# Will this change to a Trainium2 kernel pass its check?

The kernel runs 3 model parts in a row (w2v, aftf, olmo1) on the 8 cores of one Trainium2 chip. It is written with Tile and Bass and kept as a source tree under src/, which a build step joins into one file. The check builds it, runs it in the instruction-level simulator with the race detector on, and compares the outputs with a reference. The source before the change passes.

## The change

~~~diff
--- a/src/aftf/load.py
+++ b/src/aftf/load.py
@@ -1,17 +1,16 @@
 from src.aftf.config import BA, BK, BM, BQ, BUP, BV, GA, GM
 from src.common.stream import blocked, folded
 def vectors(K):
-    nc, i, s = K.nc, K.ins, K.A["vec2_b"]
+    i, t, loads = K.ins, K.A["vec2_b"], []
     for name, c, n in (("g_a", GA, 8), ("b_a", BA, 8), ("b_q", BQ, 1), ("b_k", BK, 1), ("b_v", BV, 1), ("g_m", GM, 8), ("b_m", BM, 8)):
-        nc.sync.dma_start(out=s[:, c : c + n], in_=i["aftf_" + name][:].rearrange("(p k) -> p k", k=n))
-    nc.sync.dma_start(out=s[:, BUP : BUP + 4], in_=i["aftf_b_mup"][:].rearrange("(j p) -> p j", p=128), allow_slow_non_contiguous=True)
-    nc.sync.dma_start(out=K.A["bkrow"][:, :], in_=i["aftf_b_k"][:].unsqueeze(0))
+        loads.append((t, t[:, c : c + n], i["aftf_" + name][:].rearrange("(p k) -> p k", k=n)))
+    loads.append((t, t[:, BUP : BUP + 4], i["aftf_b_mup"][:].rearrange("(j p) -> p j", p=128), "by elements"))
+    loads.append((K.A["bkrow"], K.A["bkrow"][:, :], i["aftf_b_k"][:].unsqueeze(0)))
+    for n, src in (("bo2", "b_o"), ("bd2", "b_mdown")):
+        loads.append((K.A[n], K.A[n][:, :], i["aftf_" + src][:].unsqueeze(0).broadcast_to([64, 1024])))
+    return loads
 def cast(K):
     K.nc.gpsimd.tensor_copy(K.A["vec2"][:, 0:39], K.A["vec2_b"][:, 0:39])
-def biases(K):
-    nc, i = K.nc, K.ins
-    nc.sync.dma_start(out=K.A["bo2"][:, :], in_=i["aftf_b_o"][:].unsqueeze(0).broadcast_to([64, 1024]))
-    nc.sync.dma_start(out=K.A["bd2"][:, :], in_=i["aftf_b_mdown"][:].unsqueeze(0).broadcast_to([64, 1024]))
 def positions(K):
     return [blocked(K, "pos", "aftf_pos")]
 def early(K):
--- a/src/common/arena.py
+++ b/src/common/arena.py
@@ -17,7 +17,7 @@
         check(plan)
         base = nc.lookup_mloc(slab).addr
         self.t = {n: nc.alloc_sbuf_tensor_at(n, list(s), t, offset=base + o) for n, (o, s, t, _, _) in plan.items()}
-        for name, shape in (("y0_root", [1280, 1024]), ("y1_root", [512, 1024]), ("y2_root", [256, 2048])):
+        for name, shape in (("y0_root", [1280, 1024]), ("y1_root", [512, 1024]), ("y2_root0", [256, 1536]), ("y2_root1", [256, 512])):
             self.t[name] = nc.dram_tensor(name, shape, BF16)
         self.pair = [nc.alloc_psum_tensor(f"pair{i}", [128, 2, 512], F32) for i in range(PAIRS)]
     def __getitem__(self, name):
--- a/src/common/stores.py
+++ b/src/common/stores.py
@@ -5,8 +5,11 @@
         return [(rows(dst, first, step, 32 * rank, 32), src[32 * h : 32 * h + 32, :]) for h, (first, step) in enumerate(stripes)]
     exchange.to_root(K, dst, parts)
 def send_rows(K, dst, src):
-    exchange.to_root(K, dst, lambda rank: [(dst[32 * rank : 32 * rank + 32, :], src[:, :])])
-def store(K, out, src):
+    exchange.to_root(K, dst, lambda rank: [(dst[32 * rank : 32 * rank + 32, :], src)])
+def store(K, *moves):
     with K.tc.If(K.rank == 0):
-        K.nc.sync.dma_start(out=K.outs[out][:, :], in_=src[:, :])
+        for dst, src in moves:
+            K.nc.sync.dma_start(out=dst, in_=src)
+def stripe_moves(K, src, stripes):
+    return [(rows(K.outs[0], first, step, 0, 256), rows(src, first, step, 0, 256)) for first, step in stripes]
 
--- a/src/common/stream.py
+++ b/src/common/stream.py
@@ -6,13 +6,13 @@
         self.turn = 0
     def put(self, K, s, loads, *marks):
         s.sp.wait(*marks)
-        for tensor, dst, src in loads:
+        for tensor, dst, src, *slow in loads:
             sem = self.ring[self.turn % RING]
             n = s.loads.get(sem.num, 0)
             if self.turn >= RING:
                 K.nc.sync.wait_ge(sem, n)
             s.loads[sem.num] = n + 16
-            K.nc.sync.dma_start(out=dst, in_=src).then_inc(sem, 16)
+            K.nc.sync.dma_start(out=dst, in_=src, allow_slow_non_contiguous=bool(slow)).then_inc(sem, 16)
             s.done.setdefault((sem, n + 16), []).append(whole(tensor))
             self.turn += 1
     def issue(self, K, name, loads):
--- a/src/olmo1/load.py
+++ b/src/olmo1/load.py
@@ -1,6 +1,6 @@
 def vectors(K):
-    nc, s = K.nc, K.A["vec3_b"]
-    nc.sync.dma_start(out=s[:, :].rearrange("p (h k) -> p h k", h=2), in_=K.ins["olmo1_g_m"][:].rearrange("(h p k) -> p h k", h=2, k=8))
+    t = K.A["vec3_b"]
+    return [(t, t[:, :].rearrange("p (h k) -> p h k", h=2), K.ins["olmo1_g_m"][:].rearrange("(h p k) -> p h k", h=2, k=8))]
 def cast(K):
     K.nc.gpsimd.tensor_copy(K.A["vec3"][:, :], K.A["vec3_b"][:, :])
 def gate_up(K, *names):
--- a/src/schedule.py
+++ b/src/schedule.py
@@ -37,13 +37,10 @@
         load.biases(K)
         load.cast(K, 16, 39)
         near.weigh(K)
-        qkv.run(K, 0)
+        qkv.run(K, 0, load.second(K) + olmo1_load.vectors(K) + olmo1_load.gate_up(K, "up00", "up01"))
         load.residual(K)
-        qkv.run(K, 1, load.second(K) + olmo1_load.gate_up(K, "up00", "up01", "gate00"))
+        qkv.run(K, 1, olmo1_load.gate_up(K, "gate00"))
         load_(K, "olmo1_0", olmo1_load.gate_up(K, "gate01"))
-        aftf_load.vectors(K)
-        olmo1_load.vectors(K)
-        aftf_load.biases(K)
         both = attend.Attend(K, (w2v.A, w2v.B))
         attend.steps(K, both, 12)
         scatter(K, "mixA_d", "mixA_s")
@@ -56,18 +53,16 @@
         attend.steps(K, both, 4)
         fold = olmo1_fold.Fold(K, 0)
         olmo1_fold.steps(K, fold, 10)
-        mlp.run(K, A, range(4), loads=aftf_load.early(K))
+        mlp.run(K, A, range(4), loads=aftf_load.vectors(K) + aftf_load.early(K))
         mlp.run(K, A, downs=range(4), beside=fold, every=2)
         scatter(K, "pA_d0", "pA_s0")
         mlp.run(K, A, downs=range(4, 8), beside=fold, every=2)
         pA = scatter(K, "pA_d1", "pA_s1", later=True)
         attend.steps(K, both, 5)
-        olmo1_fold.steps(K, fold)
         pA()
         scatter(K, "mixB_d", "mixB_s")
         aftf_load.cast(K)
     with exchange.round_of(K, 6, "x1_d", "hB_d", "mix2_d", "h2_d0", "h2_d1", "y0_root"):
-        load_(K, "olmo1_1", olmo1_load.gate_up(K, "up10", "up11"))
         finish.run(K, A, ("stg2", 0))
         enter.run(K, a["yA"])
         project.matmuls(K, B)
@@ -78,12 +73,12 @@
         x1()
         gather(K, "hB_d", "hB_s")
         near.flip(K)
+        olmo1_fold.steps(K, fold)
+        warm.run(K, 40)
+        mix.run(K, aftf_load.late(K) + olmo1_load.gate_up(K, "up10", "up11"))
+        scatter(K, "mix2_d", "mix2_s")
         fold = olmo1_fold.Fold(K, 1)
-        olmo1_fold.steps(K, fold, 4)
-        warm.run(K, 40)
-        mix.run(K, aftf_load.late(K))
-        scatter(K, "mix2_d", "mix2_s")
-        olmo1_fold.steps(K, fold, 4)
+        olmo1_fold.steps(K, fold, 8)
         mlp.run(K, B, (0, 1))
         load_(K, "olmo1_2", olmo1_load.gate_up(K, "gate10", "gate11"))
         project.matmuls(K, P)
@@ -93,7 +88,7 @@
             project.columns(K, p)
             gather(K, p.hd, p.h)
         stores.send_stripes(K, a["y0_root"], w2v.A.stripes, a["yA"])
-        olmo1_fold.steps(K, fold, 4)
+        olmo1_fold.steps(K, fold, 7)
         mlp.run(K, B, (3,), (0, 1))
     with exchange.round_of(K, 5, "p2_0_d0", "p2_0_d1", "z3_d", "pB_d0", "pB_d1"):
         mlp.run(K, C, range(4), range(4), loads=olmo1_load.down(K, "dn00", "dn01"))
@@ -115,27 +110,29 @@
         scatter(K, "pB_d0", "pB_s0")
         scatter(K, "pB_d1", "pB_s1")
     load_(K, "olmo1_3", olmo1_load.down(K, "dn10", "dn11"))
-    with exchange.round_of(K, 9, "p2_1_d0", "p2_1_d1", "y0_root", "y1_root", "y2_root", *(f"p3_d{c}" for c in range(4))):
+    with exchange.round_of(K, 10, "p2_1_d0", "p2_1_d1", "y0_root", "y1_root", "y2_root0", "y2_root1", *(f"p3_d{c}" for c in range(4))):
         scatter(K, "p2_1_d0", "p2_1_s0")
         scatter(K, "p2_1_d1", "p2_1_s1")
         for q in range(4):
             gateup.quarter(K, q)
-        for c in range(2):
-            down.part(K, c)
-            scatter(K, f"p3_d{c}", f"p3_s{c}")
+        stores.store(K, *stores.stripe_moves(K, a["y0_root"], w2v.A.stripes))
         finish.run(K, B)
         stores.send_stripes(K, a["y0_root"], w2v.B.stripes, a["yB"])
-        for c in range(2, 4):
-            down.part(K, c)
-            scatter(K, f"p3_d{c}", f"p3_s{c}")
         finish.run(K, D)
         stores.send_stripes(K, a["y1_root"], ((0, 1), (256, 1)), a["y2"])
         for c in range(4):
+            down.part(K, c)
+            scatter(K, f"p3_d{c}", f"p3_s{c}")
+            if c == 2:
+                stores.store(K, *stores.stripe_moves(K, a["y0_root"], w2v.B.stripes), (K.outs[1][:, :], a["y1_root"][:, :]))
+                down.total(K, 0)
+        for c in range(1, 4):
             down.total(K, c)
-        stores.send_rows(K, a["y2_root"], a["y3"])
-    stores.store(K, 0, a["y0_root"])
-    stores.store(K, 1, a["y1_root"])
-    stores.store(K, 2, a["y2_root"])
+            if c > 1:
+                stores.send_rows(K, a[f"y2_root{c - 2}"], a["y3"][:, (0, 1536)[c - 2] : (1536, 2048)[c - 2]])
+    for c in range(2):
+        cols = slice((0, 1536)[c], (1536, 2048)[c])
+        stores.store(K, (K.outs[2][:, cols], a[f"y2_root{c}"][:, :]))
 def gather(K, dst, src, later=False):
     return exchange.gather(K, K.A[dst][:, :, :], K.A[src][:, :, :], later)
 def scatter(K, dst, src, later=False):
--- a/src/w2v/qkv.py
+++ b/src/w2v/qkv.py
@@ -12,9 +12,10 @@
     vec, kT, v = a["vec1"], a["kT"], a["v"]
     with section(K, f"qkv{b}") as s:
         vT = biased(K, s, a["vT"], 0, a.pair[0], BV, s.pe.tick(columns(K, a.pair[0], "wv1", b)))
-        K.stream.put(K, s, loads, vT)
         biased(K, s, kT, BLOCK * b, a.pair[1], BK, s.pe.tick(columns(K, a.pair[1], "wk1", b)))
-        queries(K, s, b, s.pe.tick(columns(K, a.pair[2], "wq1", b)))
+        full = s.pe.tick(columns(K, a.pair[2], "wq1", b))
+        K.stream.put(K, s, loads, full)
+        queries(K, s, b, full)
         s.pe.wait(vT)
         ps = a.half(6)[:, 0:640]
         for t in range(5):
~~~

## Review

The change moves loads, splits y2_root in two and stores the outputs in parts. What does the schedule issue before and between the moved loads and folds, up to line 80?

~~~text
$ cat -n src/schedule.py | sed -n '1,80p'
1	from src.aftf import enter, mix, near
2	from src.aftf import groups as aftf_groups
3	from src.aftf import load as aftf_load
4	from src.aftf import plan as aftf_plan
5	from src.common import arena, consts, exchange, finish, mlp, project, stores, warm
6	from src.common.context import Kernel
7	from src.olmo1 import down, gateup
8	from src.olmo1 import enter as olmo1_enter
9	from src.olmo1 import fold as olmo1_fold
10	from src.olmo1 import load as olmo1_load
11	from src.olmo1 import plan as olmo1_plan
12	from src.w2v import attend, load, qkv
13	from src.w2v import enter as w2v_enter
14	from src.w2v import config as w2v
15	from src.w2v import plan as w2v_plan
16	from src.w2v.groups import GROUP
17	PLAN = {**consts.PLAN, **w2v_plan.PLAN, **aftf_plan.PLAN, **olmo1_plan.PLAN}
18	def run(tc, ins, outs):
19	    nc = tc.nc
20	    with nc.sbuf_tensor("arena", [128, arena.SIZE // 4], arena.F32) as slab:
21	        K = Kernel(tc, ins, outs, arena.Arena(nc, slab, PLAN))
22	        with tc.manual_schedule():
23	            stages(K)
24	def stages(K):
25	    a, load_ = K.A, K.stream.issue
26	    A, B, (C, D), P = GROUP["A"], GROUP["B"], aftf_groups.STRIPES, aftf_groups.PROJECT
27	    load_(K, "first", load.first(K))
28	    K.read_rank()
29	    load.norm_vectors(K)
30	    consts.make(K)
31	    load_(K, "heads", load.entered(K) + load.heads(K) + aftf_load.positions(K) + load.kept(K))
32	    load.other_vectors(K)
33	    with exchange.round_of(K, 6, "h0_1", "mixA_d", "mixB_d", "hA_d", "pA_d0", "pA_d1"):
34	        load.cast(K, 0, 16)
35	        w2v_enter.run(K)
36	        gather(K, "h0_1", "h0_s")
37	        load.biases(K)
38	        load.cast(K, 16, 39)
39	        near.weigh(K)
40	        qkv.run(K, 0)
41	        load.residual(K)
42	        qkv.run(K, 1, load.second(K) + olmo1_load.gate_up(K, "up00", "up01", "gate00"))
43	        load_(K, "olmo1_0", olmo1_load.gate_up(K, "gate01"))
44	        aftf_load.vectors(K)
45	        olmo1_load.vectors(K)
46	        aftf_load.biases(K)
47	        both = attend.Attend(K, (w2v.A, w2v.B))
48	        attend.steps(K, both, 12)
49	        scatter(K, "mixA_d", "mixA_s")
50	        olmo1_load.cast(K)
51	        attend.steps(K, both, 4)
52	        project.matmuls(K, A)
53	        project.norm(K, A)
54	        project.columns(K, A)
55	        gather(K, "hA_d", "hA_s")
56	        attend.steps(K, both, 4)
57	        fold = olmo1_fold.Fold(K, 0)
58	        olmo1_fold.steps(K, fold, 10)
59	        mlp.run(K, A, range(4), loads=aftf_load.early(K))
60	        mlp.run(K, A, downs=range(4), beside=fold, every=2)
61	        scatter(K, "pA_d0", "pA_s0")
62	        mlp.run(K, A, downs=range(4, 8), beside=fold, every=2)
63	        pA = scatter(K, "pA_d1", "pA_s1", later=True)
64	        attend.steps(K, both, 5)
65	        olmo1_fold.steps(K, fold)
66	        pA()
67	        scatter(K, "mixB_d", "mixB_s")
68	        aftf_load.cast(K)
69	    with exchange.round_of(K, 6, "x1_d", "hB_d", "mix2_d", "h2_d0", "h2_d1", "y0_root"):
70	        load_(K, "olmo1_1", olmo1_load.gate_up(K, "up10", "up11"))
71	        finish.run(K, A, ("stg2", 0))
72	        enter.run(K, a["yA"])
73	        project.matmuls(K, B)
74	        project.columns(K, aftf_groups.ENTER)
75	        x1 = gather(K, "x1_d", "x1_s", later=True)
76	        project.norm(K, B)
77	        project.columns(K, B)
78	        x1()
79	        gather(K, "hB_d", "hB_s")
80	        near.flip(K)
~~~

Which folds, rounds, sends and stores follow line 80 of the schedule?

~~~text
$ cat -n src/schedule.py | sed -n '81,142p'
81	        fold = olmo1_fold.Fold(K, 1)
82	        olmo1_fold.steps(K, fold, 4)
83	        warm.run(K, 40)
84	        mix.run(K, aftf_load.late(K))
85	        scatter(K, "mix2_d", "mix2_s")
86	        olmo1_fold.steps(K, fold, 4)
87	        mlp.run(K, B, (0, 1))
88	        load_(K, "olmo1_2", olmo1_load.gate_up(K, "gate10", "gate11"))
89	        project.matmuls(K, P)
90	        project.norm(K, P)
91	        mlp.run(K, B, (2,))
92	        for p in (C, D):
93	            project.columns(K, p)
94	            gather(K, p.hd, p.h)
95	        stores.send_stripes(K, a["y0_root"], w2v.A.stripes, a["yA"])
96	        olmo1_fold.steps(K, fold, 4)
97	        mlp.run(K, B, (3,), (0, 1))
98	    with exchange.round_of(K, 5, "p2_0_d0", "p2_0_d1", "z3_d", "pB_d0", "pB_d1"):
99	        mlp.run(K, C, range(4), range(4), loads=olmo1_load.down(K, "dn00", "dn01"))
100	        scatter(K, "p2_0_d0", "p2_0_s0")
101	        mlp.run(K, C, downs=range(4, 8))
102	        scatter(K, "p2_0_d1", "p2_0_s1")
103	        mlp.run(K, B, downs=(2, 3, 4), beside=fold, every=2)
104	        finish.run(K, C, ("stg2", 2))
105	        olmo1_enter.run(K, a["y2"])
106	        mlp.run(K, B, downs=(5, 6))
107	        olmo1_enter.columns(K)
108	        z3 = gather(K, "z3_d", "z3_s", later=True)
109	        mlp.run(K, B, downs=(7,))
110	        mlp.run(K, D, range(4))
111	        down.residual(K)
112	        olmo1_fold.steps(K, fold)
113	        mlp.run(K, D, downs=range(8))
114	        z3()
115	        scatter(K, "pB_d0", "pB_s0")
116	        scatter(K, "pB_d1", "pB_s1")
117	    load_(K, "olmo1_3", olmo1_load.down(K, "dn10", "dn11"))
118	    with exchange.round_of(K, 9, "p2_1_d0", "p2_1_d1", "y0_root", "y1_root", "y2_root", *(f"p3_d{c}" for c in range(4))):
119	        scatter(K, "p2_1_d0", "p2_1_s0")
120	        scatter(K, "p2_1_d1", "p2_1_s1")
121	        for q in range(4):
122	            gateup.quarter(K, q)
123	        for c in range(2):
124	            down.part(K, c)
125	            scatter(K, f"p3_d{c}", f"p3_s{c}")
126	        finish.run(K, B)
127	        stores.send_stripes(K, a["y0_root"], w2v.B.stripes, a["yB"])
128	        for c in range(2, 4):
129	            down.part(K, c)
130	            scatter(K, f"p3_d{c}", f"p3_s{c}")
131	        finish.run(K, D)
132	        stores.send_stripes(K, a["y1_root"], ((0, 1), (256, 1)), a["y2"])
133	        for c in range(4):
134	            down.total(K, c)
135	        stores.send_rows(K, a["y2_root"], a["y3"])
136	    stores.store(K, 0, a["y0_root"])
137	    stores.store(K, 1, a["y1_root"])
138	    stores.store(K, 2, a["y2_root"])
139	def gather(K, dst, src, later=False):
140	    return exchange.gather(K, K.A[dst][:, :, :], K.A[src][:, :, :], later)
141	def scatter(K, dst, src, later=False):
142	    return exchange.scatter(K, K.A[dst][:, :, :], K.A[src][:, :, :], later)
~~~

The schedule shows that the new early stores at line 123 read y0_root inside the last round, before its close, and that the load of up10 and up11 moves from line 70 into mix.run at line 84. How does src/common/exchange.py count and wait for a round?

~~~text
$ cat -n src/common/exchange.py | sed -n '1,40p'
1	from contextlib import contextmanager
2	from concourse import mybir
3	from concourse.replica_groups import get_cc_xor_peer_info
4	from src.common.section import whole
5	from src.common.types import CORES, GROUPS
6	@contextmanager
7	def round_of(K, transfers, *filled):
8	    outs = [whole(K.A[n]) for n in filled]
9	    with K.tc.collective(replica_groups=GROUPS, shared_outs=outs, sems=transfers) as cc:
10	        K.round = (cc, iter(cc.sems))
11	        yield
12	        assert next(K.round[1], None) is None, "the round has transfers left"
13	def send(K, dst, src, later, **how):
14	    cc, sems = K.round
15	    arrived = next(sems)
16	    with K.nc.named_scope("send_" + src.tensor.name):
17	        inc = cc.remote_dma_broadcast_einops(dst, src, remote_sem=arrived, **how)
18	        if later:
19	            return lambda: cc.wait_inc(arrived, inc, acquire=[dst], block_collective=True)
20	        cc.wait_inc(arrived, inc, acquire=[dst])
21	def gather(K, dst, src, later=False):
22	    flat = src if len(src.shape) == 2 else src.rearrange("p k t -> p (k t)")
23	    return send(K, dst, flat, later, repeat="R p c -> S p R c")
24	def scatter(K, dst, src, later=False):
25	    return send(K, dst, src, later, rearrange="R p S c -> S p R c")
26	def to_root(K, dst, parts):
27	    cc, sems = K.round
28	    arrived = next(sems)
29	    for place, src in parts(0):
30	        K.nc.sync.dma_start(out=place, in_=src)
31	    for arm in K.tc.SwitchCoreId([mybir.EngineType.Pool], n=128):
32	        rank = arm.logical % CORES
33	        if rank:
34	            peer = get_cc_xor_peer_info(arm.logical, rank)
35	            for place, src in parts(rank):
36	                cc.remote_dma(place, src, remote_sem=arrived, pid=peer.peer_pid, routing_id=peer.peer_routing_id, dma_engine_mask=peer.peer_dma_mask)
37	        else:
38	            masks = [get_cc_xor_peer_info(arm.logical + r, r).peer_dma_mask for r in range(1, CORES)]
39	            cc.wait_entry_barrier(synchronizes=[whole(dst)])
40	            cc.wait_inc(arrived, len(parts(0)) * sum(m.bit_count() for m in masks), acquire=[whole(dst)])
~~~

The stream put of the change hands its marks to a section object, s. How does src/common/section.py, which line 4 of src/common/exchange.py imports, turn the marks into waits and hand the done entries to Tile?

~~~text
$ cat -n src/common/section.py | sed -n '1,40p'
1	from contextlib import contextmanager
2	ENGINES = ("tensor", "scalar", "vector", "gpsimd")
3	def whole(t):
4	    return t[tuple(slice(None) for _ in t.shape)]
5	class Clock:
6	    def __init__(self, section, engine, sem):
7	        self.section, self.engine, self.sem, self.n, self.seen = section, engine, sem, 0, {}
8	    def tick(self, step):
9	        step.then_inc(self.sem, 1)
10	        self.n += 1
11	        return self, self.n
12	    def wait(self, *marks):
13	        for clock, n in marks:
14	            if clock.section is self.section and self.seen.get(clock, 0) < n:
15	                self.seen[clock] = n
16	                self.engine.wait_ge(clock.sem, n)
17	class Section:
18	    def __init__(self, nc, sems, done):
19	        self.done, self.at_end, self.loads = done, {}, {}
20	        self.sp = Clock(self, nc.sync, None)
21	        self.clocks = [Clock(self, getattr(nc, e), sem) for e, sem in zip(ENGINES, sems)]
22	        self.pe, self.act, self.dve, self.pool = self.clocks
23	    def free(self, mark, *tensors):
24	        self.done.setdefault((mark[0].sem, mark[1]), []).extend(map(whole, tensors))
25	    def last(self, clock, *tensors):
26	        for t in tensors:
27	            self.at_end[clock, t.name] = t
28	    def close(self):
29	        for (clock, _), t in self.at_end.items():
30	            self.free((clock, clock.n), t)
31	        for c in self.clocks:
32	            if c.n:
33	                self.done.setdefault((c.sem, c.n), [])
34	@contextmanager
35	def section(K, name):
36	    done = {}
37	    with K.nc.named_scope(name), K.tc.tile_critical(name=name, done=done):
38	        s = Section(K.nc, K.sems, done)
39	        yield s
40	        s.close()
~~~

The change moves the loads in src/w2v/qkv.py behind the query matmuls, with full as the mark instead of vT. Which tensors and marks does the section of src/w2v/qkv.py use?

~~~text
$ cat -n src/w2v/qkv.py | sed -n '1,48p'
1	from src.common.section import section
2	from src.common.types import ACTF, ALU
3	from src.w2v.config import BLOCK
4	from src.w2v.load import BK, BQ, BV
5	def parts(K, b, k):
6	    h = K.A[f"h0_{b}"]
7	    if b == 0:
8	        return h[:, k, 0:512], h[:, k, 512:640]
9	    return h[:, :, 80 * k : 80 * k + 64], h[:, :, 80 * k + 64 : 80 * k + 80]
10	def run(K, b, loads=()):
11	    nc, a = K.nc, K.A
12	    vec, kT, v = a["vec1"], a["kT"], a["v"]
13	    with section(K, f"qkv{b}") as s:
14	        vT = biased(K, s, a["vT"], 0, a.pair[0], BV, s.pe.tick(columns(K, a.pair[0], "wv1", b)))
15	        K.stream.put(K, s, loads, vT)
16	        biased(K, s, kT, BLOCK * b, a.pair[1], BK, s.pe.tick(columns(K, a.pair[1], "wk1", b)))
17	        queries(K, s, b, s.pe.tick(columns(K, a.pair[2], "wq1", b)))
18	        s.pe.wait(vT)
19	        ps = a.half(6)[:, 0:640]
20	        for t in range(5):
21	            step = nc.tensor.transpose(ps[:, 128 * t : 128 * t + 128], a["vT"][:, 128 * t : 128 * t + 128], a["ident"][:, :])
22	        s.act.wait(s.pe.tick(step))
23	        s.act.tick(nc.scalar.copy(v[:, 5 * b : 5 * b + 5, :], ps.rearrange("p (t f) -> p t f", t=5)))
24	        s.last(s.pe, a[f"h0_{b}"], a["wk1"], a["wq1"], a["wv1"], a["vT"], a["ident"])
25	        s.last(s.act, kT, v, vec, a.pair[0], a.pair[1], a.pair[3])
26	        s.last(s.dve, a["qA"], a["qB"], vec, a.pair[2])
27	def columns(K, ps, w, b):
28	    nc, a = K.nc, K.A
29	    for half, n in ((0, 512), (1, 128)):
30	        for k in range(8):
31	            step = nc.tensor.matmul(ps[:, half, 0:n], lhsT=a[w][:, k, :], rhs=parts(K, b, k)[half], start=k == 0, stop=k == 7)
32	    return step
33	def biased(K, s, out, c0, ps, bias, full):
34	    s.act.wait(full)
35	    for half, c, n in ((0, c0, 512), (1, c0 + 512, 128)):
36	        step = K.nc.scalar.activation(out=out[:, c : c + n], in_=ps[:, half, 0:n], func=ACTF.Identity, bias=K.A["vec1"][:, bias : bias + 1])
37	    return s.act.tick(step)
38	def queries(K, s, b, full):
39	    a, ps, bq = K.A, K.A.pair[2], K.A["vec1"][:, BQ : BQ + 1]
40	    if b == 0:
41	        moves = [(g, c, bank, odd, n, 2) for g, odd in (("qA", 1), ("qB", 0)) for c, bank, n in ((0, 0, 256), (256, 1, 64))]
42	    else:
43	        moves = [("qA", 320, 0, 1, 192, 2), ("qB", 320, 0, 0, 192, 2), ("qB", 512, 0, 384, 128, 1), ("qB", 640, 1, 0, 128, 1)]
44	    s.dve.wait(full)
45	    for g, c, bank, c0, n, by in moves:
46	        src = ps[:, bank, c0 : c0 + n] if by == 1 else ps[:, bank, 0 : 2 * n].rearrange("p (n two) -> p n two", two=2)[:, :, c0]
47	        step = K.nc.vector.tensor_scalar(out=a[g][:, c : c + n], in0=src, scalar1=bq, scalar2=0.125, op0=ALU.add, op1=ALU.mult)
48	    s.dve.tick(step)
~~~

The placement of the SBUF tensors is in the plans that src/schedule.py joins at line 17. Where does src/w2v/plan.py place its tensors, and which of them share bytes with tensors that the change now loads earlier or later?

~~~text
$ cat -n src/w2v/plan.py | sed -n '1,53p'
1	from src.common.types import BF16, F32
2	KB = 1024
3	PLAN = {
4	    **{f"xt{t}": ((46 + 2 * t) * KB, (128, 1024), BF16, 0, 0) for t in range(5)},
5	    "xe1": (56 * KB, (80, 1024), BF16, 0, 0),
6	    "h0_s": (58 * KB, (128, 8, 80), BF16, 0, 1),
7	    "h0_0": (0, (128, 8, 640), BF16, 0, 1),
8	    "h0_1": (10 * KB, (128, 8, 640), BF16, 0, 1),
9	    "wq1": (121 * KB, (128, 8, 128), BF16, 0, 1),
10	    "wk1": (123 * KB, (128, 8, 128), BF16, 0, 1),
11	    "wv1": (125 * KB, (128, 8, 128), BF16, 0, 1),
12	    "vT": (190 * KB, (128, 640), BF16, 1, 1),
13	    "qA": (135 * KB, (128, 512), BF16, 1, 6),
14	    "qB": (136 * KB, (128, 768), BF16, 1, 6),
15	    "kT": (137 * KB + 512, (128, 1280), BF16, 1, 6),
16	    "v": (140 * KB, (128, 10, 128), BF16, 1, 6),
17	    "p0": (142 * KB + 512, (128, 640), BF16, 2, 6),
18	    "p1": (142 * KB + 1792, (128, 640), BF16, 2, 6),
19	    "p2": (142 * KB + 3072, (128, 640), BF16, 2, 6),
20	    "p3": (142 * KB + 4352, (128, 640), BF16, 2, 6),
21	    **{f"pT{i}": ((181 * KB, 147 * KB + 512)[i // 2] + 4480 * (i % 2), (128, 5, 448), BF16, 2, 6) for i in range(4)},
22	    "wo1": (70 * KB, (128, 8, 1024), BF16, 0, 7),
23	    "wup1": (86 * KB, (128, 8, 512), BF16, 0, 9),
24	    "wdn1": (94 * KB, (128, 4, 1024), BF16, 0, 11),
25	    "xA": (102 * KB, (64, 1024), F32, 0, 8),
26	    "xB": (106 * KB, (96, 1024), F32, 0, 13),
27	    "xAb": (110 * KB, (64, 1024), BF16, 0, 1),
28	    "xBb": (112 * KB, (96, 1024), BF16, 0, 1),
29	    "mixA_s": (114 * KB, (128, 8, 64), BF16, 2, 4),
30	    "mixA_d": (115 * KB, (128, 8, 64), BF16, 0, 4),
31	    "mixB_s": (116 * KB, (128, 8, 96), BF16, 3, 7),
32	    "mixB_d": (117 * KB + 512, (128, 8, 96), BF16, 0, 7),
33	    "hA_s": (121 * KB, (128, 8, 64), BF16, 4, 6),
34	    "hB_s": (122 * KB, (128, 8, 96), BF16, 7, 9),
35	    "hA_d": (127 * KB, (128, 8, 512), BF16, 0, 6),
36	    "hB_d": (143 * KB, (128, 8, 768), BF16, 7, 9),
37	    "hidA": (159 * KB, (128, 4, 512), BF16, 6, 6),
38	    "hidB": (159 * KB, (128, 4, 768), BF16, 9, 11),
39	    **{f"pA_s{h}": (165 * KB + 4096 * h, (128, 8, 256), BF16, 6, 8) for h in range(2)},
40	    **{f"pA_d{h}": (173 * KB + 4096 * h, (128, 8, 256), BF16, 0, 8) for h in range(2)},
41	    **{f"pB_s{h}": (181 * KB + 6144 * h, (128, 8, 384), BF16, 11, 13) for h in range(2)},
42	    **{f"pB_d{h}": (143 * KB + 6144 * h, (128, 8, 384), BF16, 11, 13) for h in range(2)},
43	    "yA": (193 * KB, (64, 1024), BF16, 8, 10),
44	    "yB": (195 * KB, (96, 1024), BF16, 13, 14),
45	    "vec1_b": (199 * KB, (128, 40), BF16, 0, 1),
46	    "vec1": (197 * KB, (128, 40), F32, 0, 13),
47	    "bo1": (66 * KB, (96, 1024), BF16, 0, 1),
48	    "bd1": (68 * KB, (96, 1024), BF16, 0, 13),
49	    "st1": (62 * KB + 512, (128, 6, 16), F32, 0, 1),
50	    "stg1": (197 * KB + 768, (128, 2, 16), F32, 4, 13),
51	    "att1": (63 * KB, (128, 20, 4), F32, 2, 6),
52	    "zg": (64 * KB, (96, 1024), BF16, 4, 7),
53	}
~~~

The joined plan at line 17 of src/schedule.py also holds the olmo1 tensors. Where does src/olmo1/plan.py place vec3_b, the up and gate weights, the fold results and y3?

~~~text
$ cat -n src/olmo1/plan.py | sed -n '1,24p'
1	from src.common.types import BF16, F32
2	KB = 1024
3	AT = {"gate00": 0, "gate01": 8, "up00": 46, "up01": 54, "gate10": 16, "gate11": 54, "up10": 8, "up11": 54}
4	SPAN = {"gate00": (2, 15), "up00": (2, 15), "gate01": (2, 8), "up01": (2, 8), "gate10": (11, 16), "up10": (9, 16), "gate11": (13, 15), "up11": (9, 12)}
5	DOWN = {"dn00": (70, 13), "dn01": (78, 13), "dn10": (165, 16), "dn11": (26, 16)}
6	PLAN = {
7	    **{n: (o * KB, (128, 8, 512), BF16, *SPAN[n]) for n, o in AT.items()},
8	    **{n: (o * KB, (128, 2, 2048), BF16, since, 17) for n, (o, since) in DOWN.items()},
9	    **{f"ft0{i}": ((16 + i) * KB, (128, 512), BF16, 6, 8) for i in range(3)},
10	    **{f"ft1{i}": ((102 + i) * KB, (128, 512), BF16, 9, 15) for i in range(3)},
11	    "z3_s": (67 * KB, (128, 8, 32), BF16, 15, 16),
12	    "z3_d": (135 * KB, (128, 8, 256), BF16, 11, 16),
13	    **{f"hid3_s{q}": ((62 + q) * KB, (128, 2, 256), BF16, 16, 17) for q in range(4)},
14	    "sg0": (193 * KB, (128, 256), F32, 16, 16),
15	    "sg1": (194 * KB, (128, 256), F32, 16, 16),
16	    "y1T": (66 * KB, (128, 256), BF16, 15, 17),
17	    **{f"p3_s{ch}": ((102, 104, 114, 116)[ch] * KB, (128, 8, 128), BF16, 17, 17) for ch in range(4)},
18	    **{f"p3_d{ch}": ((127 + 2 * ch) * KB, (128, 8, 128), BF16, 16, 17) for ch in range(4)},
19	    **{f"y3T{ch}": (67 * KB + 512 + 256 * (ch % 2), (128, 128), BF16, 17, 17) for ch in range(2)},
20	    **{f"y3T{ch}": (66 * KB + 512 + 256 * (ch % 2), (128, 128), BF16, 17, 17) for ch in (2, 3)},
21	    "y3": (121 * KB, (32, 2048), BF16, 17, 17),
22	    "vec3": (197 * KB + 320, (128, 16), F32, 0, 15),
23	    "vec3_b": (197 * KB + 384, (128, 16), BF16, 0, 5),
24	}
~~~

The plans place up00 to up01 over xt0 to xt4, xe1 and h0_s, and up10 and up11 over gate01 and up01. The hazards are PSUM held by a fold now paused, load semaphore counts, the bytes under moved loads, y0_root read in an open round, and inc counts of split roots. Which PSUM and tensors does src/olmo1/fold.py use?

~~~text
$ cat -n src/olmo1/fold.py | sed -n '1,35p'
1	from src.common.section import section
2	from src.common.types import ALU
3	class Fold:
4	    def __init__(self, K, c):
5	        self.K, self.c, self.i, self.scaled, self.added = K, c, 0, [], []
6	        self.todo = [(w, k) for w in ("up", "gate") for k in range(8)]
7	    def into(self, s, _):
8	        self.s = s
9	    def step(self):
10	        if self.i < len(self.todo):
11	            self.scaled.append(self.scale(*self.todo[self.i]))
12	        if 0 < self.i <= len(self.todo):
13	            self.add(*self.todo[self.i - 1])
14	        self.i += 1
15	    def scale(self, w, k):
16	        s, a, nc = self.s, self.K.A, self.K.nc
17	        high, g, t = a[f"{w}{self.c}1"], a["vec3"], a[f"ft{self.c}{self.i % 3}"]
18	        s.last(s.dve, high, g, t)
19	        s.dve.wait(*self.added[-2:-1])
20	        return s.dve.tick(nc.vector.tensor_scalar(out=t[:, :], in0=high[:, k, :], scalar1=g[:, 8 + k : 9 + k], scalar2=None, op0=ALU.mult))
21	    def add(self, w, k):
22	        s, a, nc = self.s, self.K.A, self.K.nc
23	        low, g, t = a[f"{w}{self.c}0"], a["vec3"], a[f"ft{self.c}{(self.i - 1) % 3}"]
24	        s.dve.wait(self.scaled[self.i - 1])
25	        s.last(s.dve, low, g, t)
26	        self.added.append(s.dve.tick(nc.vector.scalar_tensor_tensor(out=low[:, k, :], in0=low[:, k, :], scalar=g[:, k : k + 1], in1=t[:, :], op0=ALU.mult, op1=ALU.add)))
27	def steps(K, fold, n=None):
28	    left = len(fold.todo) + 1 - fold.i
29	    n = left if n is None else min(n, left)
30	    if not n:
31	        return
32	    with section(K, f"fold{fold.c}{fold.i}") as s:
33	        fold.into(s, None)
34	        for _ in range(n):
35	            fold.step()
~~~

The schedule gives the vectors and the two broadcast biases of aftf to the first mlp.run of group A. Where does src/common/mlp.py put these loads, behind which mark, and which PSUM banks does it use beside the fold?

~~~text
$ cat -n src/common/mlp.py | sed -n '1,58p'
1	from src.common.section import section
2	from src.common.types import ACTF
3	def chunks(T):
4	    n = 8 if 8 * T <= 512 else 4
5	    return [(r, n) for r in range(0, 8, n)]
6	class Banks:
7	    def __init__(self, K, s):
8	        self.K, self.s, self.i, self.emptied = K, s, 0, []
9	    def take(self, n):
10	        self.s.pe.wait(*self.emptied[-2:-1] if self.i > 1 else ())
11	        self.i += 1
12	        return self.K.A.bank(6 + (self.i - 1) % 2)[:, 0:n]
13	    def give(self, mark):
14	        self.emptied.append(mark)
15	        return mark
16	def up(K, s, p, banks, tiles):
17	    nc, a, T = K.nc, K.A, p.T
18	    h, w, hid = a[p.hd], a[p.wup], a[p.hid]
19	    for j in tiles:
20	        for r0, nr in chunks(T):
21	            ps = banks.take(nr * T)
22	            for k in range(8):
23	                cols = h[:, r0 : r0 + nr, T * k : T * k + T]
24	                mm = nc.tensor.matmul(ps, lhsT=w[:, k, 128 * j : 128 * j + 128], rhs=cols, start=k == 0, stop=k == 7)
25	            s.act.wait(s.pe.tick(mm))
26	            b, out = a[p.vec][:, p.bup + j : p.bup + j + 1], hid[:, j, r0 * T : r0 * T + nr * T]
27	            s.last(s.pe, h, w)
28	            s.last(s.act, hid, a[p.vec], a.pair[3])
29	            banks.give(s.act.tick(nc.scalar.activation(out=out, in_=ps, func=ACTF.Gelu_apprx_tanh, bias=b)))
30	            yield
31	def down(K, s, p, banks, tiles):
32	    nc, a, T = K.nc, K.A, p.T
33	    w, hid = a[p.wdn], a[p.hid]
34	    s.pe.wait(*banks.emptied[-1:])
35	    for j in tiles:
36	        for r0, nr in chunks(T):
37	            ps = banks.take(nr * T)
38	            for k in range(4):
39	                mm = nc.tensor.matmul(ps, lhsT=w[:, k, 128 * j : 128 * j + 128], rhs=hid[:, k, r0 * T : r0 * T + nr * T], start=k == 0, stop=k == 3)
40	            e, copy = ((s.dve, nc.vector.tensor_copy), (s.act, nc.scalar.copy))[banks.i % 2]
41	            e.wait(s.pe.tick(mm))
42	            out = a[f"{p.ps}{j // 4}"]
43	            s.last(s.pe, w, hid)
44	            s.last(e, out, a.pair[3])
45	            banks.give(e.tick(copy(out[:, r0 : r0 + nr, T * (j % 4) : T * (j % 4) + T], ps.rearrange("p (s t) -> p s t", t=T))))
46	            yield
47	def run(K, p, ups=(), downs=(), beside=None, loads=(), every=1):
48	    a = K.A
49	    with section(K, f"mlp_{p.hid}_{len(ups)}{len(downs)}") as s:
50	        banks = Banks(K, s)
51	        if beside:
52	            beside.into(s, (4,))
53	        for steps in (up(K, s, p, banks, ups), down(K, s, p, banks, downs)):
54	            for _ in steps:
55	                if banks.i == 1:
56	                    K.stream.put(K, s, loads, (s.pe, 1))
57	                if beside and banks.i % every == 0:
58	                    beside.step()
~~~

The stripe stores depend on the row helper and on the stripes of A and B, which src/schedule.py takes from src/w2v/config.py. Which rows do first, step, base and count select there, for 256 rows and for 32?

~~~text
$ cat -n src/w2v/config.py | sed -n '1,22p'
1	from dataclasses import dataclass
2	from concourse import bass
3	D, HEADS, HD, HID = 1024, 16, 64, 4096
4	BLOCK, BLOCKS, TOKENS = 640, 2, 1280
5	EPS = 1e-5
6	@dataclass(frozen=True)
7	class Group:
8	    name: str
9	    stripes: tuple
10	    spans: tuple
11	    @property
12	    def tokens(self):
13	        return 256 * len(self.stripes)
14	    @property
15	    def mine(self):
16	        return 32 * len(self.stripes)
17	A = Group("A", ((1, 2), (513, 2)), ((0, 320), (320, 192)))
18	B = Group("B", ((0, 2), (512, 2), (1024, 1)), ((0, 320), (320, 448)))
19	def rows(ap, first, step, start, n):
20	    if step == 1:
21	        return ap[bass.ds(start + first, n), :]
22	    return ap.rearrange("(n two) d -> n two d", two=2)[bass.ds(start + first // 2, n), first % 2, :]
~~~

The fold holds no PSUM, and fold 1 now counts 8 + 7 + 3 steps, the 3 from six bank takes of mlp at every=2, so line 112 gets left = 16 + 1 - 18 = -1 and opens an empty section. A has 2 stripes, B 3, on distinct rows of y0_root. New hazard: up01 at 54 to 62 KB covers h0_s at 58 KB, and the qkv0 section never reads h0_1. Which lines of the docs speak of tile_critical, shared outputs and done?

~~~text
$ grep -rnE 'tile_critical|shared_outs|wait_inc|done=|block_collective' docs
(library or docs, not printed)
~~~

The grep in docs pointed, among other lines, to 02-tile.md lines 86 to 87 and 118 to 160. What do these say of sends, of done= and of a body without instructions?

~~~text
$ cat -n docs/trainium-docs/programming-models/02-tile.md | sed -n '86,165p'
(library or docs, not printed)
~~~

By 02-tile.md line 114, the sends of a tc.collective share four completion semaphores by default. By lines 149 to 154, with done=, tensors that alloc_sbuf_tensor_at placed on shared bytes under different names are aliases, save one for which the kernel builds its own SBTensorHandle; outside a section's body and at its edges, Tile orders accesses to them as if they overlapped in a single tensor. Lines 86 to 165 do not mention a body without instructions. Two matters stay open: that empty section and ten slots for one round. The lines that were read close most counts and the order of the moved loads, folds and sends. Does the changed kernel pass its check?

## Verdict

1. Early up00 and up01: up01 (54 to 62 KB) covers h0_s at 58 KB. The qkv0 section never reads h0_1, but h0_s and up01 are aliases under 02-tile.md line 154, and the send of h0_s stands ahead of the load in the schedule, so the load likely waits for the send.
2. Ring: mlp.run now puts 11 vector loads ahead of the early ones. stream.py line 13 waits before a semaphore is reused, and counts start at section entry. vec2_b lies under eight keys, all of which must be reached. Closed.
3. Fold 0 pauses at 10 + 2 + 2 = 14 of 17 steps, and ends before mix loads up10 and up11 over gate01 and up01. It uses no PSUM. Fold 1 has scaled all eight up slices in 8 steps before gate11 replaces up11. Closed.
4. Fold 1 then runs 8 + 7 + 3 = 18 steps, so line 112 gets left = -1 and opens an empty section. No line read forbids it. Open, and the largest risk.
5. The early store reads odd rows of y0_root, acquired in round 2, while peers write even rows and rows from 1024. The bytes differ. Whether the race detector compares exact bytes was not read.
6. Ten transfers match ten slots, but the slot limit was not read. Totals 0 to 2 precede the first y2 send, and total 3 the second. The y0 B and y1 sends precede their store.
7. On balance the kernel likely passes.

Forecast: passes.

## The check

~~~text
tile_stack_w2v_aftf_olmo1.py: 37 modules, 1232 lines
Relative error of output 0 in the simulator: 3.564e-03
Relative error of output 1 in the simulator: 4.761e-03
Relative error of output 2 in the simulator: 5.818e-03
1 passed
~~~

## What the pass rests on

The check passed with relative errors of 3.564e-03, 4.761e-03 and 5.818e-03, so the empty section and the ten slots did no harm. The change moved both the end of fold 0 and the load of up10 over gate01. In which order do these two now stand in src/schedule.py?

~~~text
$ cat -n src/schedule.py | sed -n '48,92p'
48	        attend.steps(K, both, 4)
49	        project.matmuls(K, A)
50	        project.norm(K, A)
51	        project.columns(K, A)
52	        gather(K, "hA_d", "hA_s")
53	        attend.steps(K, both, 4)
54	        fold = olmo1_fold.Fold(K, 0)
55	        olmo1_fold.steps(K, fold, 10)
56	        mlp.run(K, A, range(4), loads=aftf_load.vectors(K) + aftf_load.early(K))
57	        mlp.run(K, A, downs=range(4), beside=fold, every=2)
58	        scatter(K, "pA_d0", "pA_s0")
59	        mlp.run(K, A, downs=range(4, 8), beside=fold, every=2)
60	        pA = scatter(K, "pA_d1", "pA_s1", later=True)
61	        attend.steps(K, both, 5)
62	        pA()
63	        scatter(K, "mixB_d", "mixB_s")
64	        aftf_load.cast(K)
65	    with exchange.round_of(K, 6, "x1_d", "hB_d", "mix2_d", "h2_d0", "h2_d1", "y0_root"):
66	        finish.run(K, A, ("stg2", 0))
67	        enter.run(K, a["yA"])
68	        project.matmuls(K, B)
69	        project.columns(K, aftf_groups.ENTER)
70	        x1 = gather(K, "x1_d", "x1_s", later=True)
71	        project.norm(K, B)
72	        project.columns(K, B)
73	        x1()
74	        gather(K, "hB_d", "hB_s")
75	        near.flip(K)
76	        olmo1_fold.steps(K, fold)
77	        warm.run(K, 40)
78	        mix.run(K, aftf_load.late(K) + olmo1_load.gate_up(K, "up10", "up11"))
79	        scatter(K, "mix2_d", "mix2_s")
80	        fold = olmo1_fold.Fold(K, 1)
81	        olmo1_fold.steps(K, fold, 8)
82	        mlp.run(K, B, (0, 1))
83	        load_(K, "olmo1_2", olmo1_load.gate_up(K, "gate10", "gate11"))
84	        project.matmuls(K, P)
85	        project.norm(K, P)
86	        mlp.run(K, B, (2,))
87	        for p in (C, D):
88	            project.columns(K, p)
89	            gather(K, p.hd, p.h)
90	        stores.send_stripes(K, a["y0_root"], w2v.A.stripes, a["yA"])
91	        olmo1_fold.steps(K, fold, 7)
92	        mlp.run(K, B, (3,), (0, 1))
~~~

What tensors does gate_up of src/olmo1/load.py load for a name, and does up10 fill the whole of its bytes at 8 to 16 KB?

~~~text
$ cat -n src/olmo1/load.py | sed -n '1,19p'
1	def vectors(K):
2	    t = K.A["vec3_b"]
3	    return [(t, t[:, :].rearrange("p (h k) -> p h k", h=2), K.ins["olmo1_g_m"][:].rearrange("(h p k) -> p h k", h=2, k=8))]
4	def cast(K):
5	    K.nc.gpsimd.tensor_copy(K.A["vec3"][:, :], K.A["vec3_b"][:, :])
6	def gate_up(K, *names):
7	    loads = []
8	    for n in names:
9	        c, h, src = int(n[-2]), int(n[-1]), K.ins["olmo1_w_" + n[:-2]]
10	        rows = src[1024 * h : 1024 * h + 1024, 512 * c : 512 * c + 512]
11	        loads.append((K.A[n], K.A[n][:, :, :], rows.rearrange("(p k) n -> p k n", k=8)))
12	    return loads
13	def down(K, *names):
14	    loads = []
15	    for n in names:
16	        c, j = int(n[-2]), int(n[-1])
17	        rows = K.ins["olmo1_w_down"][512 * c : 512 * c + 512, :].rearrange("(p j) n -> p j n", j=4)
18	        loads.append((K.A[n], K.A[n][:, :, :], rows[:, 2 * j : 2 * j + 2, :]))
19	    return loads
~~~

In src/schedule.py the last steps of fold 0 (line 76) stand ahead of mix.run with up10 and up11 (line 78), and gate_up fills each of these tensors whole. Does the kernel fail when these two lines trade places, so that up10 lands on gate01 before fold 0 has read its last slices?

The order of lines 76 and 78 of src/schedule.py likely guards gate01. Fold 0 has run 14 of 17 steps, so its last ones still read gate01 slices 6 and 7, and up10 lies on the same 8 to 16 KB. With the fold behind mix.run, the load is traced ahead of these steps. The two tensors are aliases under 02-tile.md line 154, so the load likely comes first, each access is likely ordered, and likely no race is seen. The scale step of fold 0 should then find bytes of up10 where it reads gate01, and the check should report a bad read.

~~~diff
--- a/src/schedule.py
+++ b/src/schedule.py
@@ -73,9 +73,9 @@
         x1()
         gather(K, "hB_d", "hB_s")
         near.flip(K)
-        olmo1_fold.steps(K, fold)
         warm.run(K, 40)
         mix.run(K, aftf_load.late(K) + olmo1_load.gate_up(K, "up10", "up11"))
+        olmo1_fold.steps(K, fold)
         scatter(K, "mix2_d", "mix2_s")
         fold = olmo1_fold.Fold(K, 1)
         olmo1_fold.steps(K, fold, 8)
~~~

Bad read: the build should succeed, and the run should stop in the scale step of fold 0 on a read of gate01, with a message of "potentially conflicting with" that likely names up10.

~~~text
tile_stack_w2v_aftf_olmo1.py: 37 modules, 1232 lines
E   concourse.bass_interp.WorkerFailure: Worker process crashed during simulation: 1 (exit code 1), 2 (exit code 1), 3 (exit code 1), 4 (exit code 1), 5 (exit code 1), 6 (exit code 1), 7 (exit code 1), 8 (exit code 1)
E   Worker 1 raised RuntimeError: Attempt to read data for sbuf tensor timed_kernel/gate01_202 (id: 115) accessed memory that's potentially conflicting with
E     - timed_kernel/up10_207 (debug: Some(OpDebugInfo(OpDebugInfoData { op_name: None, tensorizer_id: None, filename: Some("tile_stack_w2v_aftf_olmo1.py"), lineno: Some(395), bass_funcname: Some("common_arena__Arena.__init__"), kernel_name: Some("test_tile_stack_w2v_aftf_olmo1:timed_kernel"), 
E    [len(self.mem_ids) = 155]
E   caused by RuntimeError: in instruction I-1765: OpDebugInfo(OpDebugInfoData { op_name: None, tensorizer_id: None, filename: Some("tile_stack_w2v_aftf_olmo1.py"), lineno: Some(738), bass_funcname: Some("olmo1_fold__Fold.scale"), kernel_name: Some("test_tile_stack_w2v_aftf_olmo1:timed_kernel/fold014"), 
E   (The other workers' errors are in this exception's `raised`, and on stderr.)
1 failed
~~~

## Why

In src/schedule.py the change moves the last steps of fold 0 into the second round, to line 76, and the load of up10 and up11 into mix.run, at line 78. By src/olmo1/plan.py, gate01 and up10 both start at 8 KB and have the same shape, and the last steps of fold 0 still read slices 6 and 7 of gate01. With these steps moved behind mix.run, the run failed in Fold.scale, in section fold014: its read of gate01 was reported as potentially conflicting with up10. That run bears out this order alone; no run tests the load ring, the early stores or the split of y2_root separately. The kernel passed where the last fold 0 steps preceded the load of up10, before and after the change, and failed where they followed it.

Read before the verdict: src/schedule.py:1-80, src/schedule.py:81-142, src/common/exchange.py:1-40, src/common/section.py:1-40, src/w2v/qkv.py:1-48, src/w2v/plan.py:1-53, src/olmo1/plan.py:1-24, src/olmo1/fold.py:1-35, src/common/mlp.py:1-58, src/w2v/config.py:1-22, docs/trainium-docs/programming-models/02-tile.md:86-165.
